# Will this change to a Trainium2 kernel pass its check?

The kernel runs 3 model parts in a row (unet, mamba780, pythia1b) on the 8 cores of one Trainium2 chip. It is written with Tile and Bass and kept as a source tree under src/, which a build step joins into one file. The check builds it, runs it in the instruction-level simulator with the race detector on, and compares the outputs with a reference. The source before the change passes.

## The change

~~~diff
--- a/src/common/exchange.py
+++ b/src/common/exchange.py
@@ -14,11 +14,15 @@
     def straight(piece, a, b):
         to_all(k, buf[:, 0:8, a:b], wide[:, a:b], "R p t -> S p R t", arrival(k, n, piece), local)
     k.pool.wait_ge(sem, value - 1)
+    if n == 2:
+        probe(k, "g2")
     straight("A", 0, cut)
     k.pool.wait_ge(sem, value)
     for h in range(2):
         to_all(k, buf[:, 8 + h, 0:width], fold[h : 32 * js : 2, :], "R (j c) t -> S (R c) (j t)", arrival(k, n, "F"), local, j=js)
     straight("B", cut, width)
+    if n == 2:
+        probe_wait(k, "g2")
 def engines(rank):
     mask = get_cc_xor_peer_info(rank, rank).peer_dma_mask
     return [e for e in range(16) if mask >> e & 1]
@@ -47,6 +51,25 @@
         r = arm.logical % CORES
         if r:
             k.pool.wait_ge(k.sem("p2p"), calls * len(engines(r)))
+            k.pool.wait_ge(k.sem("mn.sqa"), 7)
+        else:
+            k.pool.nop()
+DBG = {"g2": [("in.x", 32), ("in.g", 16), ("in.v1", 32), ("in.v", 256), ("in.grp", 1), ("in.pe", 3), ("in.dv", 9)],
+       "p24": [("un.qa", 2), ("un.qd", 3), ("un.cv", 4), ("un.res", 2), ("un.sc", 6), ("un.mx", 12), ("un.st", 10)],
+       "po": [("mc.ac", 5), ("mc.pe", 5), ("mc.dv", 6), ("md.ac", 7), ("md.dv", 9), ("md.pe", 1), ("mf.pe", 5)]}
+def probe(k, name):
+    for arm in k.pool.switch_core_id(n=128):
+        r = arm.logical % CORES
+        if r == 0:
+            k.pool.nop()
+            continue
+        peer = get_cc_xor_peer_info(arm.logical, r)
+        k.pool.remote_sem_update(k.sem(DBG[name][r - 1][0]), k.sem("mn.sqa"), peer.peer_pid, peer.peer_routing_id, 1 << engines(r)[0])
+def probe_wait(k, name):
+    for arm in k.pool.switch_core_id(n=128):
+        if arm.logical % CORES == 0:
+            for r in range(1, CORES):
+                k.pool.wait_ge(k.sem(DBG[name][r - 1][0]), DBG[name][r - 1][1] + 1)
         else:
             k.pool.nop()
 
--- a/src/mamba/output.py
+++ b/src/mamba/output.py
@@ -1,4 +1,4 @@
-from src.common.exchange import to_all
+from src.common.exchange import probe, probe_wait, to_all
 from src.common.kernel import ALU, AXIS, BF
 from src.common.roots import by_act
 from src.common.stream import RING, TURN, ring
@@ -39,8 +39,10 @@
     p.wait_ge(k.sem("mg.sq"), 1)
     to_all(k, s["ssg24"][:].unsqueeze(2), s["ssq"][128 - LAST : 128, 2:3], "R p i -> S p R i", here, sent)
     p.wait_ge(k.sem("mo.p24"), 1)
+    probe(k, "p24")
     for n in range(3):
         to_all(k, s["r24"][:, :, 512 * n : 512 * n + 512], s["p24"][32 * n : 32 * n + LAST, :], "R (h a) c -> S (R a) h c", here, sent, h=2)
+    probe_wait(k, "p24")
 def sum24(k, bank):
     s, pe, v, dv = k.sb, k.pe, k.dve, k.sem("mo.dv24")
     bank_s = bank[:, 12 * LAST : 13 * LAST]
--- a/src/pythia/output.py
+++ b/src/pythia/output.py
@@ -1,4 +1,4 @@
-from src.common.exchange import deal, to_all
+from src.common.exchange import deal, probe, probe_wait, to_all
 from src.common.kernel import ALU, AXIS
 from src.common.stream import RING, TURN, ring
 from src.common.turn import columns, turn
@@ -31,7 +31,9 @@
     v.wait_ge(k.sem("po.pe"), 1)
     v.tensor_copy(s["po"][:].rearrange("p c t -> p (c t)"), bank[:, 0 : TOK * CHUNKS]).then_inc(dv, 1)
     p.wait_ge(dv, 3)
+    probe(k, "po")
     deal(k, s["rv"][:], s["po"][:].rearrange("p c t -> p (c t)"), "R p (S f) -> S p R f", k.sem("po.r"), k.sem("mg.l"))
+    probe_wait(k, "po")
 def reduce_dve(k):
     s, v, dv = k.sb, k.dve, k.sem("po.dv")
     v.wait_ge(k.sem("po.r"), 16)
~~~

## Review

The change adds probe and probe_wait around to_all and deal, sending semaphore updates from nonzero cores to core 0. What do to_all, deal, engines and the existing end of src/common/exchange.py look like, and what does each wait for?

~~~text
$ cat -n src/common/exchange.py | sed -n '1,80p'
1	from concourse.replica_groups import get_cc_xor_peer_info
2	from src.common.kernel import CORES
3	PIECES = 64
4	def to_all(k, dst, src, pattern, arrived, local, **sizes):
5	    return k.pool.remote_dma_broadcast_einops(dst, src, remote_sem=arrived, local_sem=local, repeat=pattern, sizes=sizes or None)
6	def deal(k, dst, src, pattern, arrived, local):
7	    return k.pool.remote_dma_broadcast_einops(dst, src, remote_sem=arrived, local_sem=local, rearrange=pattern)
8	def arrival(k, n, piece):
9	    return k.sem(f"ag{n % 2}{piece}")
10	def gather160(k, n, buf, wide, fold, cut, sem, value):
11	    width = wide.shape[1]
12	    js = width // 128
13	    local = k.sem(f"agl{n}")
14	    def straight(piece, a, b):
15	        to_all(k, buf[:, 0:8, a:b], wide[:, a:b], "R p t -> S p R t", arrival(k, n, piece), local)
16	    k.pool.wait_ge(sem, value - 1)
17	    straight("A", 0, cut)
18	    k.pool.wait_ge(sem, value)
19	    for h in range(2):
20	        to_all(k, buf[:, 8 + h, 0:width], fold[h : 32 * js : 2, :], "R (j c) t -> S (R c) (j t)", arrival(k, n, "F"), local, j=js)
21	    straight("B", cut, width)
22	def engines(rank):
23	    mask = get_cc_xor_peer_info(rank, rank).peer_dma_mask
24	    return [e for e in range(16) if mask >> e & 1]
25	GAIN = sum(len(engines(r)) for r in range(1, CORES))
26	def to_rank0(k, moves, sem):
27	    for arm in k.pool.switch_core_id(n=128):
28	        r = arm.logical % CORES
29	        if r == 0:
30	            k.pool.nop()
31	            continue
32	        peer = get_cc_xor_peer_info(arm.logical, r)
33	        assert peer.peer_dma_mask == sum(1 << e for e in engines(r))
34	        todo = moves(r)
35	        for i, (dst, src) in enumerate(todo):
36	            mask = sum(1 << e for e in engines(r)[i :: len(todo)])
37	            k.pool.remote_dma(dst, src, k.sem(sem), k.sem("p2p"), peer.peer_pid, peer.peer_routing_id, mask)
38	def on_rank0_wait(k, sem, value, ready):
39	    for arm in k.pool.switch_core_id(n=128):
40	        if arm.logical % CORES == 0:
41	            k.pool.wait_ge(k.sem(sem), value)
42	        else:
43	            k.pool.nop()
44	    k.pool.nop().then_inc(k.sem(ready), 1)
45	def sends_done(k, calls):
46	    for arm in k.pool.switch_core_id(n=128):
47	        r = arm.logical % CORES
48	        if r:
49	            k.pool.wait_ge(k.sem("p2p"), calls * len(engines(r)))
50	        else:
51	            k.pool.nop()
~~~

The pool engine carries the exchange code, and on_rank0_wait and sends_done branch on rank. Hazards to work: a DBG semaphore on core 0 whose waits the extra increment can meet early, a final count below the DBG value, mn.sqa reached by other increments, and order on the pool. Where do the un.* semaphores of the p24 group and mn.sqa occur in src/?

~~~text
$ grep -rnE '"(un\.(qa|qd|cv|res|sc|mx|st)|mn\.sqa)"' src
src/mamba/norm.py:6:SPLIT = (("mn.sqd", range(0, 6)), ("mn.sqa", range(6, 10)))
src/mamba/norm.py:15:        k.act.activation(sq[:, ch], y[:, ch], ACT.Square).then_inc(k.sem("mn.sqa"), 1)
src/unet/conv.py:9:    pe, cv = k.pe, k.sem("un.cv")
src/unet/conv.py:60:    vec, v, cv = k.sb["vec"], k.dve, k.sem("un.cv")
src/unet/conv.py:72:    s, vec, v, cv, dv = k.sb, k.sb["vec"], k.dve, k.sem("un.cv"), k.sem("un.res")
src/unet/attention.py:12:        pe.wait_ge(k.sem("un.qa"), 1)
src/unet/attention.py:13:        pe.wait_ge(k.sem("un.qd"), 1)
src/unet/attention.py:15:        pe.wait_ge(k.sem("un.qa"), 2)
src/unet/attention.py:16:        pe.wait_ge(k.sem("un.qd"), 2)
src/unet/attention.py:18:        pe.wait_ge(k.sem("un.mx"), 2 * t - 2)
src/unet/attention.py:22:    pe.matmul(hi[:], q[64:128, at : at + 128], key[64:128, :]).then_inc(k.sem("un.sc"), 1)
src/unet/attention.py:25:    v.wait_ge(k.sem("un.sc"), t + 1)
src/unet/attention.py:28:        v.tensor_reduce(k.sb["negm"][:, head, col : col + 1], k.ps[bank][:], AXIS.X, ALU.max, negate=True).then_inc(k.sem("un.mx"), 1)
src/unet/attention.py:35:    k.pe.wait_ge(k.sem("un.mx"), value)
src/unet/attention.py:38:    mm.then_inc(k.sem("un.st"), 1)
src/unet/attention.py:47:        pe.wait_ge(k.sem("un.qa"), 2)
src/unet/attention.py:48:        pe.wait_ge(k.sem("un.qd"), 2)
src/unet/attention.py:50:        pe.wait_ge(k.sem("un.qd"), 3)
src/unet/attention.py:56:    mm.then_inc(k.sem("un.st"), 1)
src/unet/attention.py:58:        a.wait_ge(k.sem("un.st"), 5)
src/unet/attention.py:60:    a.wait_ge(k.sem("un.st"), 2 + rt if rt < 3 else 6)
src/unet/attention.py:71:    mm.then_inc(k.sem("un.st"), 1)
src/unet/attention.py:72:    a.wait_ge(k.sem("un.st"), 7 + pair)
src/unet/attention.py:79:        k.pe.wait_ge(k.sem("un.mx"), 12)
src/unet/attention.py:86:        mm.then_inc(k.sem("un.st"), 1)
src/unet/attention.py:94:    mm.then_inc(k.sem("un.st"), 1)
src/unet/attention.py:99:    a.wait_ge(k.sem("un.st"), 9 + i)
src/unet/attention.py:124:    k.act.wait_ge(k.sem("un.st"), 1)
src/unet/qkv.py:35:    s, a, v, qa, qd = k.sb, k.act, k.dve, k.sem("un.qa"), k.sem("un.qd")
src/unet/qkv.py:52:    v.tensor_tensor(s["v0"][:, 3], k.ps[5][:, 0:160], s["bvb"][:], ALU.add).then_inc(k.sem("un.qd"), 1)
~~~

mn.sqa lies in src/mamba/norm.py line 6 and line 15. What does src/main.py call to build the phases?

~~~text
$ cat -n src/main.py | sed -n '1,80p'
1	from src import schedule
2	from src.common.kernel import Kernel
3	from src.mamba.config import SHARD as MAMBA_SHARD
4	from src.pythia.config import SHARD as PYTHIA_SHARD
5	from src.unet.config import SHARD as UNET_SHARD
6	def input_shard_spec():
7	    return UNET_SHARD | MAMBA_SHARD | PYTHIA_SHARD
8	def tile_stack_unet_mamba780_pythia1b_kernel(tc, ins, outs):
9	    schedule.run(Kernel(tc, ins, outs))
~~~

The un.* counts are open. Which increments of un.st, un.mx and un.sc stand in src/unet/attention.py lines 1 to 80, and what waits at which value?

~~~text
$ cat -n src/unet/attention.py | sed -n '1,80p'
1	from src.common.exchange import PIECES
2	from src.common.kernel import ACT, ALU, AXIS
3	from src.common.tables import EXP_LN, load_table
4	from src.unet import qkv
5	RING = ((6, 7), (0, 1))
6	TURNED = ((2, 3), (4, 5))
7	def score(k, t):
8	    pe, s = k.pe, k.sb
9	    lo, hi = (k.ps[b] for b in RING[t % 2])
10	    q, key, at = (s["q0"], s["k0"], 128 * t) if t < 4 else (s["qs"], s["ks"], 128 * (t - 4))
11	    if t == 0:
12	        pe.wait_ge(k.sem("un.qa"), 1)
13	        pe.wait_ge(k.sem("un.qd"), 1)
14	    elif t == 4:
15	        pe.wait_ge(k.sem("un.qa"), 2)
16	        pe.wait_ge(k.sem("un.qd"), 2)
17	    if t >= 2:
18	        pe.wait_ge(k.sem("un.mx"), 2 * t - 2)
19	    if t == 5:
20	        pe.wait_ge(k.sem("un.ex"), 1)
21	    pe.matmul(lo[:], q[0:64, at : at + 128], key[0:64, :])
22	    pe.matmul(hi[:], q[64:128, at : at + 128], key[64:128, :]).then_inc(k.sem("un.sc"), 1)
23	def maximum(k, t):
24	    v = k.dve
25	    v.wait_ge(k.sem("un.sc"), t + 1)
26	    for i, bank in enumerate(RING[t % 2]):
27	        head, col = (i, t) if t < 4 else (2, t - 4 + 2 * i)
28	        v.tensor_reduce(k.sb["negm"][:, head, col : col + 1], k.ps[bank][:], AXIS.X, ALU.max, negate=True).then_inc(k.sem("un.mx"), 1)
29	def spread(k, bank, base, head, cols):
30	    for i, col in enumerate(cols):
31	        lhs = k.sb["negm"][:, head, col : col + 1].to_broadcast([128, 64])
32	        mm = k.pe.matmul(bank[base : base + 64, 128 * i : 128 * i + 128], lhs, k.sb["eye_bf"][:], tile_position=(0, base))
33	    return mm
34	def minus_max(k, bank, rows, value):
35	    k.pe.wait_ge(k.sem("un.mx"), value)
36	    for base, head, cols in rows:
37	        mm = spread(k, bank, base, head, cols)
38	    mm.then_inc(k.sem("un.st"), 1)
39	def scores_t(k, bank, cols, base, key, q, mrow):
40	    rows = slice(base, base + 64)
41	    k.pe.matmul(bank[:, cols], key[rows], q[rows], start=True, stop=False)
42	    return k.pe.matmul(bank[:, cols], k.sb["inv64"][rows], mrow[rows], start=False, stop=True)
43	def own(k, rt):
44	    pe, a, s, ex = k.pe, k.act, k.sb, k.sem("un.ex")
45	    if rt == 0:
46	        pe.wait_ge(ex, 1)
47	        pe.wait_ge(k.sem("un.qa"), 2)
48	        pe.wait_ge(k.sem("un.qd"), 2)
49	    elif rt == 1:
50	        pe.wait_ge(k.sem("un.qd"), 3)
51	    else:
52	        pe.wait_ge(ex, 2 * rt - 1)
53	    r = slice(128 * rt, 128 * rt + 128)
54	    for i, b in enumerate(TURNED[rt % 2]):
55	        mm = scores_t(k, k.ps[b], slice(0, 512), 64 * i, s["k0"][:, r], s["q0"][:], s["mrow"][:])
56	    mm.then_inc(k.sem("un.st"), 1)
57	    if rt == 3:
58	        a.wait_ge(k.sem("un.st"), 5)
59	        a.copy(s["mrowc"][:], k.ps[6][:, 0:256]).then_inc(ex, 1)
60	    a.wait_ge(k.sem("un.st"), 2 + rt if rt < 3 else 6)
61	    for i, b in enumerate(TURNED[rt % 2]):
62	        a.activation(s["pt"][:, i, rt], k.ps[b][:], ACT.Exp).then_inc(ex, 1)
63	def shared(k, pair):
64	    pe, a, s, ex = k.pe, k.act, k.sb, k.sem("un.ex")
65	    pe.wait_ge(ex, 8 if pair == 0 else 10)
66	    for rt in range(2):
67	        for half in range(2):
68	            r = slice(256 * pair + 128 * rt, 256 * pair + 128 * rt + 128)
69	            bank, cols = k.ps[TURNED[pair][half]], slice(256 * rt, 256 * rt + 256)
70	            mm = scores_t(k, bank, cols, 64 * half, s["ks"][:, r], s["qs"][:], s["mrowc"][:])
71	    mm.then_inc(k.sem("un.st"), 1)
72	    a.wait_ge(k.sem("un.st"), 7 + pair)
73	    for half in range(2):
74	        src = k.ps[TURNED[pair][half]][:].rearrange("p (r t) -> p r t", r=2)
75	        a.activation(s["ptc"][:, 2 * pair : 2 * pair + 2, 256 * half : 256 * half + 256], src, ACT.Exp).then_inc(ex, 1)
76	def mix_own(k, rt):
77	    k.pe.wait_ge(k.sem("un.ex"), 2 * rt + 3 if rt < 3 else 10)
78	    if rt == 0:
79	        k.pe.wait_ge(k.sem("un.mx"), 12)
80	    for bank in (0, 1):
~~~

The remaining un.st sites lie below line 80. What do src/unet/attention.py lines 80 to 140 increment and wait for?

~~~text
$ cat -n src/unet/attention.py | sed -n '80,140p'
80	    for bank in (0, 1):
81	        for head in range(2):
82	            val = k.sb["ones_bf"][:, 0:64] if bank else k.sb["v0"][:, rt, 64 * head : 64 * head + 64]
83	            mm = k.pe.matmul(k.ps[bank][64 * head : 64 * head + 64, :], val, k.sb["pt"][:, head, rt], start=(rt == 0), stop=(rt == 3),
84	                             tile_position=(0, 64 * head))
85	    if rt == 3:
86	        mm.then_inc(k.sem("un.st"), 1)
87	def mix_shared(k):
88	    k.pe.wait_ge(k.sem("un.ex"), 14)
89	    for rt in range(4):
90	        for bank, val in ((6, k.sb["v0"][:, rt, 128:160]), (7, k.sb["ones_bf"][:, 0:32])):
91	            for j in range(4):
92	                mm = k.pe.matmul(k.ps[bank][32 * j : 32 * j + 32, 0:128], val, k.sb["ptc"][:, rt, 128 * j : 128 * j + 128],
93	                                 start=(rt == 0), stop=(rt == 3), tile_position=(0, 32 * j))
94	    mm.then_inc(k.sem("un.st"), 1)
95	def normalize(k, i):
96	    a, v, s = k.act, k.dve, k.sb
97	    rec, mixed, sums, h = (("rec0", k.ps[0][:], k.ps[1][:], "h0"), ("rec1", k.ps[6][:, 0:128], k.ps[7][:, 0:128], "h1"))[i]
98	    ln = k.sem("un.ln")
99	    a.wait_ge(k.sem("un.st"), 9 + i)
100	    a.activation(s[rec][:], sums, ACT.Ln).then_inc(ln, 1)
101	    a.wait_ge(ln, 1 + 2 * i)
102	    a.activation(s[rec][:], s[rec][:], ACT.Exp, scale=-1.0).then_inc(ln, 1)
103	    v.wait_ge(ln, 2 + 2 * i)
104	    if i == 0:
105	        v.wait_ge(k.sem("agl2"), PIECES)
106	    v.tensor_tensor(s[h][:], mixed, s[rec][:], ALU.mult).then_inc(k.sem("un.h"), 1)
107	def run(k, act_gap):
108	    load_table(k, EXP_LN)
109	    qkv.query_key(k)
110	    qkv.shared_query(k)
111	    qkv.evacuate(k, act_gap)
112	    score(k, 0)
113	    score(k, 1)
114	    qkv.shared_key(k)
115	    score(k, 2)
116	    qkv.value(k, (0, 1))
117	    score(k, 3)
118	    qkv.value(k, (2, 3))
119	    for t in range(4):
120	        maximum(k, t)
121	    qkv.evacuate_value(k)
122	    score(k, 4)
123	    minus_max(k, k.ps[0], ((0, 0, range(4)), (64, 1, range(4))), 8)
124	    k.act.wait_ge(k.sem("un.st"), 1)
125	    k.act.copy(k.sb["mrow"][:], k.ps[0][:]).then_inc(k.sem("un.ex"), 1)
126	    own(k, 0)
127	    own(k, 1)
128	    score(k, 5)
129	    maximum(k, 4)
130	    maximum(k, 5)
131	    own(k, 2)
132	    minus_max(k, k.ps[6], ((0, 2, (0, 1)), (64, 2, (2, 3))), 12)
133	    own(k, 3)
134	    mix_own(k, 0)
135	    mix_own(k, 1)
136	    shared(k, 0)
137	    mix_own(k, 2)
138	    shared(k, 1)
139	    mix_own(k, 3)
140	    normalize(k, 0)
~~~

The counts of un.cv and un.res are open. What do the lines of src/unet/conv.py show?

~~~text
$ cat -n src/unet/conv.py | sed -n '1,80p'
1	from src.common.exchange import PIECES, arrival, gather160
2	from src.common.groupnorm import DVE_STEPS, combine, moments, moments_both
3	from src.common.kernel import ACT, ALU, BF
4	from src.common.stream import loaded
5	from src.unet.config import B1, B2, BA, CHUNKS, CUT, G1, G2, GA, POS, S1, S2, TAPS, ZERO
6	from src.unet import load
7	from src.unet.plan import L_C1, L_C2
8	def convolve(k, c, w, ready, g, wide, fold, between=None):
9	    pe, cv = k.pe, k.sem("un.cv")
10	    def taps(chunks, a, b, begin, end):
11	        for n, j in enumerate(TAPS):
12	            lo, hi = max(a, 1 - j), min(b, POS + 1 - j)
13	            pe.wait_ge(*ready[n])
14	            for ch in chunks:
15	                mm = pe.matmul(wide[:, lo:hi], w[:, ch, j, 0:128], g[:, ch, lo + j - 1 : hi + j - 1], start=(begin and n + ch == 0),
16	                               stop=(end and n == 2 and ch == 7), skip_group_check=True)
17	        return mm
18	    pe.wait_ge(arrival(k, c, "A"), 16)
19	    taps(range(8), 0, CUT - 1, True, False)
20	    pe.wait_ge(arrival(k, c, "F"), 32)
21	    taps((8, 9), 0, POS, False, False)
22	    pe.wait_ge(arrival(k, c, "B"), 16)
23	    taps(range(8), CUT - 1, POS, False, True).then_inc(cv, 1)
24	    if between:
25	        between(k)
26	    for n, j in enumerate(TAPS):
27	        for ch in range(CHUNKS):
28	            for q in range(4):
29	                lo, hi = max(128 * q, 1 - j), min(128 * q + 128, POS + 1 - j)
30	                mm = pe.matmul(fold[32 * q : 32 * q + 32, lo - 128 * q : hi - 128 * q], w[:, ch, j, 128:160], g[:, ch, lo + j - 1 : hi + j - 1],
31	                               start=(n + ch == 0), stop=(n == 2 and ch == CHUNKS - 1), tile_position=(0, 32 * q))
32	    mm.then_inc(cv, 1)
33	def activate(k, n, src0, src1, func):
34	    s, a, h = k.sb, k.act, k.sem("un.h")
35	    if n:
36	        a.wait_ge(k.sem(f"agl{n - 1}"), PIECES)
37	    a.wait_ge(k.sem("gn.dv"), DVE_STEPS * n + 19)
38	    a.activation(s["h0"][:], src0, func, bias=s["gn_bi"][:, 0:1], scale=s["gn_sc"][:, 0:1]).then_inc(h, 1)
39	    a.wait_ge(k.sem("gn.dv"), DVE_STEPS * n + 20)
40	    a.activation(s["h1"][:], src1, func, bias=s["gn_bi"][:, 1:2], scale=s["gn_sc"][:, 1:2]).then_inc(h, 1)
41	def send(k, n, buf):
42	    gather160(k, n, k.sb[buf], k.sb["h0"][:], k.sb["h1"], CUT, k.sem("un.h"), 2 * n + 2)
43	def block1(k):
44	    s, vec, v, a = k.sb, k.sb["vec"], k.dve, k.act
45	    wide, fold = k.ps[0][:].bitcast(BF)[:, 0:512], k.ps[1][:].bitcast(BF)[:, 0:128]
46	    v.wait_ge(k.sem("in.pe"), 1)
47	    k.pe.wait_ge(k.sem("in.grp"), 1)
48	    moments_both(k, 0, wide, fold)
49	    load.first_vectors(k)
50	    combine(k, 0, vec[:, G1], vec[:, B1], vec[:, ZERO])
51	    a.wait_ge(k.sem("gn.dv"), 2)
52	    a.copy(s["x0"][:], wide)
53	    a.copy(s["x1"][:], fold)
54	    activate(k, 0, wide, fold, ACT.Silu)
55	    send(k, 0, "gA")
56	def convolve1(k):
57	    ready = [loaded(k, L_C1), loaded(k, L_C1 + 1), (k.sem("w.c1"), 48)]
58	    convolve(k, 0, k.sb["wc1"], ready, k.sb["gA"], k.ps[4], k.ps[5], load.vectors)
59	def block2(k):
60	    vec, v, cv = k.sb["vec"], k.dve, k.sem("un.cv")
61	    wide, fold = k.ps[4][:], k.ps[5][:, 0:128]
62	    v.wait_ge(k.sem("in.dv"), 9)
63	    for a, src in enumerate((wide, fold)):
64	        v.wait_ge(cv, 1 + a)
65	        moments(k, 1, a, src, vec[:, S1])
66	    combine(k, 1, vec[:, G2], vec[:, B2], vec[:, S1])
67	    activate(k, 1, wide, fold, ACT.Silu)
68	    send(k, 1, "gB")
69	def convolve2(k):
70	    convolve(k, 1, k.sb["wc2"], [loaded(k, L_C2 + n) for n in range(3)], k.sb["gB"], k.ps[2], k.ps[3])
71	def block3(k):
72	    s, vec, v, cv, dv = k.sb, k.sb["vec"], k.dve, k.sem("un.cv"), k.sem("un.res")
73	    v.wait_ge(k.sem("un.h"), 2)
74	    for a, (out, bank, x) in enumerate((("xn0", k.ps[2][:], "x0"), ("xn1", k.ps[3][:, 0:128], "x1"))):
75	        v.wait_ge(cv, 3 + a)
76	        v.scalar_tensor_tensor(s[out][:], bank, vec[:, S2, a : a + 1], s[x][:], ALU.add, ALU.add).then_inc(dv, 1)
77	        v.wait_ge(dv, 1 + a)
78	        moments(k, 2, a, s[out][:], vec[:, ZERO])
79	    combine(k, 2, vec[:, GA], vec[:, BA], vec[:, ZERO])
80	    activate(k, 2, s["xn0"][:], s["xn1"][:], ACT.Identity)
~~~

The un.st and un.mx sites agree with the DBG values. The probe also raises mn.sqa on ranks 1 to 7. Which waits on mn.sqa does src/mamba/norm.py hold, at which values?

~~~text
$ cat -n src/mamba/norm.py | sed -n '1,35p'
1	from src.common.exchange import arrival
2	from src.common.kernel import ACT, ALU
3	from src.common.roots import by_pool
4	from src.mamba.config import CH, CHUNKS, EPS
5	GATHER = 4
6	SPLIT = (("mn.sqd", range(0, 6)), ("mn.sqa", range(6, 10)))
7	def squares(k):
8	    y, sq = k.sb["yT"], k.sb["sq"]
9	    for eng in (k.dve, k.act):
10	        for piece, value in (("A", 48), ("F", 96), ("B", 48)):
11	            eng.wait_ge(arrival(k, GATHER, piece), value)
12	    for ch in SPLIT[0][1]:
13	        k.dve.tensor_tensor(sq[:, ch], y[:, ch], y[:, ch], ALU.mult).then_inc(k.sem("mn.sqd"), 1)
14	    for ch in SPLIT[1][1]:
15	        k.act.activation(sq[:, ch], y[:, ch], ACT.Square).then_inc(k.sem("mn.sqa"), 1)
16	def sums(k, bank):
17	    s, pe, v, tp, dv = k.sb, k.pe, k.dve, k.sem("mn.pe"), k.sem("mn.dv")
18	    for name, chunks in SPLIT:
19	        pe.wait_ge(k.sem(name), len(chunks))
20	    for i in range(3):
21	        for ch in range(CHUNKS):
22	            mm = pe.matmul(bank[:, i : i + 1], s["sq"][:, ch, 128 * i : 128 * i + 128], s["wcol"][:, ch : ch + 1], start=(ch == 0), stop=(ch == 9))
23	    mm.then_inc(tp, 1)
24	    v.wait_ge(tp, 1)
25	    v.tensor_scalar(s["rst"][:], bank[:, 0:3], 1.0 / CH, EPS, ALU.mult, ALU.add).then_inc(dv, 1)
26	    k.pool.wait_ge(dv, 1)
27	    by_pool(k, s["rst"][:]).then_inc(k.sem("mn.pool"), 1)
28	def spread(k, bank):
29	    s, pe, tp = k.sb, k.pe, k.sem("mn.pe")
30	    pe.wait_ge(k.sem("mn.pool"), 1)
31	    for i in range(3):
32	        mm = pe.matmul(bank[:, 128 * i : 128 * i + 128], s["rst"][:, i : i + 1].to_broadcast([128, 128]), s["eye"][:])
33	    mm.then_inc(tp, 1)
34	    k.dve.wait_ge(tp, 2)
35	    k.dve.tensor_copy(s["Rb"][:], bank[:, 0:384]).then_inc(k.sem("mn.dv"), 1)
~~~

Whether the g2 probe precedes the Mamba norm depends on the schedule. In what order do the pool, act and dve phases stand in src/schedule.py?

~~~text
$ cat -n src/schedule.py | sed -n '1,80p'
1	from concourse import mybir
2	from src.common import arena, stream
3	from src.common.exchange import GAIN, PIECES, arrival, on_rank0_wait, sends_done
4	from src.common.kernel import BF
5	from src.common.warm import warm
6	from src.common.tables import EXP, GELU, SILU, SQRT, load_table
7	from src.mamba import conv as m_conv, decay, gate, norm, output as m_output, plan as mamba, prep, proj, rows, ssd
8	from src.pythia import attention as p_attention, ffn, norm as p_norm, output as p_output, plan as pythia, prep as p_prep, qkv as p_qkv
9	from src.unet import attention, conv, load, output, plan as unet
10	from src.unet.config import TAPS
11	def after_gather(k, n, eng=None):
12	    (eng or k.sp).wait_ge(k.sem(f"agl{n}"), PIECES)
13	def unet_layer(k):
14	    load.dmas(k)
15	    stream.issue(k, unet.L_C1, unet.taps(k, 1, TAPS[:2]))
16	    q, key = unet.query_key(k, "q"), unet.query_key(k, "k")
17	    load.turn(k)
18	    prep.columns_begin(k)
19	    rows.squares_begin(k)
20	    prep.masks(k)
21	    conv.block1(k)
22	    load.late_dmas(k)
23	    k.act.wait_ge(arrival(k, 0, "B"), 16)
24	    prep.dmas(k)
25	    warm(k, 22, k.ps[7])
26	    conv.convolve1(k)
27	    after_gather(k, 0)
28	    stream.issue(k, unet.L_C2, unet.taps(k, 2, TAPS) + q[:1])
29	    conv.block2(k)
30	    after_gather(k, 1)
31	    stream.issue(k, unet.L_K, key[:1] + q[1:] + key[1:])
32	    after_gather(k, 1, k.act)
33	    stream.issue_by(k.act, k.sem("w.v"), unet.value(k))
34	    stream.issue_by(k.act, k.sem("w.o"), unet.out(k))
35	    warm(k, 20, k.ps[0])
36	    conv.convolve2(k)
37	    after_gather(k, 1, k.pool)
38	    stream.issue_by(k.pool, k.sem("w.qkv"), pythia.attention(k, "q"))
39	    conv.block3(k)
40	    after_gather(k, 2)
41	    stream.issue(k, mamba.L_U, mamba.loads(k))
42	    stream.issue(k, pythia.L_KP, pythia.early(k))
43	    stream.issue(k, mamba.L_O, mamba.output_loads(k))
44	    after_gather(k, 2, k.pool)
45	    stream.issue_by(k.pool, k.sem("w.dt"), mamba.dt_loads(k))
46	    prep.columns(k, k.ps[7])
47	    prep.diagonals(k)
48	    warm(k, 18, k.ps[5])
49	    attention.run(k, p_prep.dmas)
50	    conv.send(k, 3, "gB")
51	    prep.gains(k)
52	    k.pe.wait_ge(k.sem("un.h"), 8)
53	    warm(k, 14, k.ps[5])
54	    output.project(k)
55	    p_prep.columns(k, k.ps[5])
56	    p_prep.keys(k, (k.ps[0], k.ps[1]), k.ps[7])
57	def mamba_stream(k, y0):
58	    after_gather(k, 4)
59	    stream.issue(k, pythia.L_VP, pythia.values(k) + pythia.up(k, 0) + pythia.up(k, 1))
60	    output.own_rows(k, y0)
61	    k.sp.wait_ge(k.sem("mj.pe"), 8)
62	    stream.issue(k, pythia.L_DN0, pythia.down(k, 0))
63	def mamba_layer(k, y0):
64	    b = k.ps
65	    k.pe.wait_ge(k.sem("pk.ac"), 6)
66	    output.turn_rows(k)
67	    norm.squares(k)
68	    proj.first(k, (b[3], b[1], b[2]))
69	    proj.dt(k, b[0])
70	    norm.sums(k, b[7])
71	    proj.channels(k, b[4], 128)
72	    decay.steps(k, b[0])
73	    proj.channels(k, b[5], 256)
74	    decay.cumulate(k, b[0])
75	    decay.fades(k, 0, b[7])
76	    norm.spread(k, b[6])
77	    m_conv.pad(k)
78	    decay.fades(k, 1, b[0])
79	    for x in (2, 0, 1, 3, 4):
80	        m_conv.scale(k, x)
~~~

The last part of the schedule is still unread. What stands in src/schedule.py lines 161 to 228?

~~~text
$ cat -n src/schedule.py | sed -n '161,228p'
161	    rows.partial_pe(k, 8, b[5], rows.copied(k, 1))
162	    p_norm.affine(k, 0, "ha")
163	    p_norm.affine(k, 1, "hm")
164	    p_output.begin(k)
165	    k.pe.wait_ge(*rows.copied(k, 2))
166	    for i, out in enumerate((b[4][:, 0:48], b[4][:, 48:96], b[6][:, 0:48])):
167	        p_qkv.project(k, i, out)
168	    rows.copy(k, 7, b[7])
169	    rows.copy(k, 8, b[5])
170	    rows.partial_send(k, 2)
171	    k.pe.wait_ge(*rows.copied(k, 3))
172	    p_qkv.finish(k, b[4][:, 0:96], b[6][:, 0:48], b[0])
173	    k.pe.wait_ge(*rows.copied(k, 5))
174	    p_attention.scores(k, b[3], b[1])
175	    p_attention.softmax(k, b[1])
176	    ffn.up(k, b[0], range(0, 4))
177	    k.pe.wait_ge(k.sem("pq.dv"), 3)
178	    p_attention.turn(k, b[3], b[4])
179	    p_attention.mix(k, b[6])
180	    ffn.up(k, b[0], range(4, 8))
181	    load_table(k, GELU)
182	    ffn.gelu(k, b[0])
183	    p_output.partial(k, b[1])
184	    p_output.send(k, b[1])
185	    on_rank0_wait(k, "un.rows", GAIN, "y0.ok")
186	def last_rows(k, y1):
187	    b = k.ps
188	    rows.finish(k, 0, b[2], rows.copied(k, 8))
189	    rows.send(k, y1[0], 0)
190	    rows.finish(k, 1, b[5])
191	    rows.send(k, y1[1], 1)
192	    rows.finish(k, 2, b[7])
193	    p_output.reduce_dve(k)
194	    rows.send(k, y1[2], 2)
195	    p_output.rows(k, b[0])
196	    for j in range(3):
197	        k.pool.wait_ge(k.sem(f"mo.own{j}"), 48)
198	        on_rank0_wait(k, f"mo.rows{j}", GAIN, f"y1.{j}")
199	    k.pool.wait_ge(k.sem("po.y"), 16)
200	    for n in range(5):
201	        k.pool.wait_ge(k.sem(f"agl{n}"), PIECES)
202	    k.pool.wait_ge(k.sem("mg.l"), 16 * 6)
203	    k.pool.wait_ge(k.sem("mr.l"), 16 * 9)
204	    sends_done(k, 4)
205	def store(k, out, dram):
206	    with k.tc.If(k.rank(k.sp) == 0):
207	        k.nc.sync.dma_start(out=out, in_=dram)
208	def run(k):
209	    arena.place(k, unet.PLAN)
210	    arena.place(k, mamba.PLAN)
211	    arena.place(k, pythia.PLAN)
212	    arena.banks(k)
213	    y0 = k.nc.dram_tensor("y0_rows", [512, 1280], BF)
214	    y1 = [k.nc.dram_tensor(f"y1_rows{j}", [128, 1536], BF) for j in range(3)]
215	    with arena.section(k, "unet"):
216	        unet_layer(k)
217	    with arena.section(k, "mamba", [("y0.ok", [y0]), *((f"y1.{j}", [y1[j]]) for j in range(3))]):
218	        mamba_stream(k, y0)
219	        mamba_layer(k, y0)
220	        pythia_layer(k)
221	        last_rows(k, y1)
222	        k.sp.wait_ge(*stream.loaded(k, pythia.L_DN1))
223	    with k.tc.manual_schedule(engines={mybir.EngineType.SP}):
224	        for half in (slice(0, 640), slice(640, 1280)):
225	            store(k, k.outs[0][:, half], y0[:, half])
226	        for j, i in enumerate(rows.BLOCKS):
227	            store(k, k.outs[1][128 * i : 128 * i + 128], y1[j][:, :])
228	        k.nc.sync.dma_start(out=k.outs[2], in_=k.sb["y2row"][:])
~~~

PE waits for mn.sqa at 4 in norm.py line 19, then reads sq chunks 0 to 9, while act gives only four increments at line 15; the g2 probe stands earlier on pool and adds one on ranks 1 to 7. What remote_sem_update adds to the two semaphores is open. Where is it defined or described in lib/?

~~~text
$ grep -rnE remote_sem_update lib/concourse
(library or docs, not printed)
~~~

The grep pointed to lib/concourse/tile.py lines 1217 to 1290. What does the data-less update do to the local and the remote semaphore?

~~~text
$ cat -n lib/concourse/tile.py | sed -n '1217,1256p'
(library or docs, not printed)
~~~

Does the extra increment of mn.sqa on ranks 1 to 7 break the wait at norm.py line 19?

## Verdict

1. The change makes ranks 1 to 7 signal rank 0 at g2, p24 and po, raising the sender's mn.sqa as local semaphore each time.
2. Before, mn.sqa had one source, the four Act squares of sq chunks 6 to 9 (norm.py line 15), and PE waited for 4 (line 19) before reading all ten chunks (line 22).
3. Now pool issues the g2 probe in gather 2 (schedule.py line 39, conv.block3), before norm.squares (line 67, in the section that follows). Its local increment brings the total by the norm to 1 + 4 = 5, so the probe and the squares of chunks 6, 7 and 8 can meet the wait for 4. Chunk 9 is then unguarded. No line read makes Act or PE wait for the probe's local completion. This fires, likely as a semaphore race; a data race on sq is the other form.
4. The in.dv target is final before g2: conv.py line 62 waits for in.dv 9 before gather 1 is sent, and peers need gather 1. The ninth in.dv increment was not read, so it is weighed as likely.
5. The un.st and un.mx counts match DBG (un.st 1+4+1+2+1+1 = 10, un.mx 2 x 6 = 12), and p24 stands after the U-Net section.
6. Deadlock: sends_done needs 7 = 4 + 3 on mn.sqa, which is reached. A cycle through probe_wait was not seen.

Forecast: semaphore race.

## The check

~~~text
tile_stack_unet_mamba780_pythia1b.py: 39 modules, 1893 lines
E   concourse.bass_interp.WorkerRaceCondition: Worker process crashed during simulation: 3 (exit code 1), 6 (exit code 1), 7 (exit code 1), 8 (exit code 1)
E   Worker 3 raised bass_rust.SemaphoreRace: PE (I-2424) waits for semaphore $138 mn_sqa >= 4, which can be met by Pool (I-1001) (incremented it to 1), Activation (I-2328) (incremented it to 2), Activation (I-2329) (incremented it to 3), Activation (I-2330) (incremented it to 4) and also by Activation (I-2328) (incremented it to 2), Activation (I-2329) (incremented it to 3), Activation (I-2330) (incremented it to 4), Activation (I-2331) (incremented it to 5): on hardware the wait may pass after either.
E   (The other workers' errors are in this exception's `raised`, and on stderr.)
1 failed
~~~

## Finding the cause

The check confirmed the cause: the probe's local increment of mn_sqa came first and lets the wait for 4 pass without Act's fourth square. Which waits and increments use p2p in src/?

~~~text
$ grep -rnE 'p2p|sends_done|probe' src
src/mamba/output.py:1:from src.common.exchange import probe, probe_wait, to_all
src/mamba/output.py:42:    probe(k, "p24")
src/mamba/output.py:45:    probe_wait(k, "p24")
src/pythia/output.py:1:from src.common.exchange import deal, probe, probe_wait, to_all
src/pythia/output.py:34:    probe(k, "po")
src/pythia/output.py:36:    probe_wait(k, "po")
src/schedule.py:3:from src.common.exchange import GAIN, PIECES, arrival, on_rank0_wait, sends_done
src/schedule.py:204:    sends_done(k, 4)
src/common/exchange.py:18:        probe(k, "g2")
src/common/exchange.py:25:        probe_wait(k, "g2")
src/common/exchange.py:41:            k.pool.remote_dma(dst, src, k.sem(sem), k.sem("p2p"), peer.peer_pid, peer.peer_routing_id, mask)
src/common/exchange.py:49:def sends_done(k, calls):
src/common/exchange.py:53:            k.pool.wait_ge(k.sem("p2p"), calls * len(engines(r)))
src/common/exchange.py:60:def probe(k, name):
src/common/exchange.py:68:def probe_wait(k, name):
~~~

The ninth increment of in.dv is still unread, and rank 0 waits for 10 there. What follows line 79 of src/unet/load.py?

~~~text
$ cat -n src/unet/load.py | sed -n '78,82p'
78	    v.tensor_copy(s["bcol"][:], cols[:, 32:36])
79	    v.tensor_copy(s["bvb"][:], k.ps[3][:, 0:160]).then_inc(dv, 1)
80	    v.wait_ge(dv, 8)
81	    v.tensor_scalar(s["bcol"][:, 0:2], s["bcol"][:, 0:2], 0.125, None, ALU.mult)
82	    v.tensor_tensor(s["vec"][:, S1], s["vec"][:, S1], s["vec"][:, TIME], ALU.add).then_inc(dv, 1)
~~~

Worker 1 may hold a report of its own about the DBG semaphores. Which reports does check.log carry besides mn_sqa?

~~~text
$ grep -rnE 'SemaphoreRace|RaceCondition|which can be met|deadlock' check.log
29:bass_rust.SemaphoreRace: PE (I-2424) waits for semaphore $138 mn_sqa >= 4, which can be met by Pool (I-991) (incremented it to 1), Activation (I-2328) (incremented it to 2), Activation (I-2329) (incremented it to 3), Activation (I-2330) (incremented it to 4) and also by Activation (I-2328) (incremented it to 2), Act
43:bass_rust.SemaphoreRace: PE (I-2424) waits for semaphore $138 mn_sqa >= 4, which can be met by Pool (I-989) (incremented it to 1), Activation (I-2328) (incremented it to 2), Activation (I-2329) (incremented it to 3), Activation (I-2330) (incremented it to 4) and also by Activation (I-2328) (incremented it to 2), Act
57:bass_rust.SemaphoreRace: PE (I-2424) waits for semaphore $138 mn_sqa >= 4, which can be met by Pool (I-1001) (incremented it to 1), Activation (I-2328) (incremented it to 2), Activation (I-2329) (incremented it to 3), Activation (I-2330) (incremented it to 4) and also by Activation (I-2328) (incremented it to 2), Ac
71:bass_rust.SemaphoreRace: PE (I-2424) waits for semaphore $138 mn_sqa >= 4, which can be met by Pool (I-995) (incremented it to 1), Activation (I-2328) (incremented it to 2), Activation (I-2329) (incremented it to 3), Activation (I-2330) (incremented it to 4) and also by Activation (I-2328) (incremented it to 2), Act
85:E   concourse.bass_interp.WorkerRaceCondition: Worker process crashed during simulation: 3 (exit code 1), 6 (exit code 1), 7 (exit code 1), 8 (exit code 1)
86:E   Worker 3 raised bass_rust.SemaphoreRace: PE (I-2424) waits for semaphore $138 mn_sqa >= 4, which can be met by Pool (I-1001) (incremented it to 1), Activation (I-2328) (incremented it to 2), Activation (I-2329) (incremented it to 3), Activation (I-2330) (incremented it to 4) and also by Activation (I-2328) (incr
~~~

The p2p semaphore is waited for at exchange.py line 53 alone, load.py line 82 gives the ninth in.dv increment, and check.log holds reports about mn_sqa with none of another semaphore. Does a local semaphore of the probe's own, waited for at 3 in sends_done, let the kernel pass?

Workers 3, 6, 7 and 8 crashed, and worker 3 names PE waiting for mn_sqa >= 4 (src/mamba/norm.py line 19), to be met by Pool's increment plus the first three Act squares, or by the four Act squares. Pool's increment is the local semaphore of remote_sem_update in probe, which the change set to mn.sqa. The g2 probe goes out in gather 2 on ranks 1 to 7, before norm.squares, so the local count reaches 1 first and the squares bring it to 5. PE can pass before the Square of chunk 9 is written. The probes were given a semaphore that already guarded the sq tile. The patch gives them probe.l, with 3 increments for the 3 probes, and sends_done waits for 3 on it instead of 7 = 4 + 3.

~~~diff
--- a/src/common/exchange.py
+++ b/src/common/exchange.py
@@ -51,7 +51,7 @@
         r = arm.logical % CORES
         if r:
             k.pool.wait_ge(k.sem("p2p"), calls * len(engines(r)))
-            k.pool.wait_ge(k.sem("mn.sqa"), 7)
+            k.pool.wait_ge(k.sem("probe.l"), 3)
         else:
             k.pool.nop()
 DBG = {"g2": [("in.x", 32), ("in.g", 16), ("in.v1", 32), ("in.v", 256), ("in.grp", 1), ("in.pe", 3), ("in.dv", 9)],
@@ -64,7 +64,7 @@
             k.pool.nop()
             continue
         peer = get_cc_xor_peer_info(arm.logical, r)
-        k.pool.remote_sem_update(k.sem(DBG[name][r - 1][0]), k.sem("mn.sqa"), peer.peer_pid, peer.peer_routing_id, 1 << engines(r)[0])
+        k.pool.remote_sem_update(k.sem(DBG[name][r - 1][0]), k.sem("probe.l"), peer.peer_pid, peer.peer_routing_id, 1 << engines(r)[0])
 def probe_wait(k, name):
     for arm in k.pool.switch_core_id(n=128):
         if arm.logical % CORES == 0:
~~~

The kernel likely passes: mn.sqa again has four increments from Act, probe.l gets three on ranks 1 to 7, and the DBG counts on rank 0 match the sites that were read. The remaining risk is a report on a DBG semaphore of rank 0, which the first run may have ended too early to show.

~~~text
tile_stack_unet_mamba780_pythia1b.py: 39 modules, 1893 lines
Relative error of output 0 in the simulator: 2.766e-03
Relative error of output 1 in the simulator: 4.697e-03
Relative error of output 2 in the simulator: 5.477e-03
1 passed
~~~

The fix was run again with one part left out at a time (lines of the changed kernel):
- src/common/exchange.py:54: needed; without it: E   concourse.bass_interp.DeadlockException: Deadlock detected!
- src/common/exchange.py:67: needed; without it: E   concourse.bass_interp.WorkerRaceCondition: Worker process crashed during simulation: 2 (exit code 1), 3 (exit code 1), 4 (exit code 1), 5 (exit code 1), 6 (exit code 1), 7 (exit code 1), 8 (exit c

## Why

In src/common/exchange.py, probe made mn.sqa the local semaphore of its remote_sem_update on ranks 1 to 7. The g2 probe stands in gather 2, ahead of norm.squares, where Act raises mn.sqa once for each of the chunks 6 to 9 of sq. PE waits for 4 in src/mamba/norm.py line 19, so Pool's increment and the first three squares can meet it before chunk 9 is written. The check raised SemaphoreRace on mn_sqa >= 4. With probe.l as local semaphore, and a wait for 3 on it in sends_done, the kernel passed; without the new line 67 of exchange.py, workers crashed with a race condition again.

In these runs, the wait for 4 on mn.sqa held while Act's four squares were its whole count, and failed once an earlier Pool increment counted towards it.

Read before the verdict: src/common/exchange.py:1-80, src/main.py:1-80, src/unet/attention.py:1-80, src/unet/attention.py:80-140, src/unet/conv.py:1-80, src/mamba/norm.py:1-35, src/schedule.py:1-80, src/schedule.py:161-228, lib/concourse/tile.py:1217-1256.
